# Will this change to a Trainium2 kernel pass its check?

The kernel runs 3 model parts in a row (unet, mamba780, pythia1b) on the 8 cores of one Trainium2 chip. It is written with Tile and Bass and kept as a source tree under src/, which a build step joins into one file. The check builds it, runs it in the instruction-level simulator with the race detector on, and compares the outputs with a reference. The source before the change passes.

## The change

~~~diff
--- a/src/common/order.py
+++ b/src/common/order.py
@@ -38,9 +38,12 @@
     def open(self, name):
         counts = self.sets[self.turn % SETS]
         self.turn += 1
-        done, s = {}, Section(counts)
+        done, s, nc = {}, Section(counts), self.tc.nc
         with self.tc.tile_critical(name=name, done=done):
             yield s
+            for c, engine in zip(counts, (nc.tensor, nc.scalar, nc.vector, nc.gpsimd)):
+                if c.n in c.early and c.tensors:
+                    c.up(engine.nop())
             for c in counts:
                 for n, tensors in sorted({**c.early, **({c.n: c.early.get(c.n, []) + c.tensors} if c.n else {})}.items()):
                     done[(c.sem, n)] = views(tensors)
--- a/src/mamba/prep.py
+++ b/src/mamba/prep.py
@@ -42,19 +42,20 @@
                         line.up(V.tensor_scalar(out=h[:, t, :], in0=src, scalar1=gain, scalar2=None, op0=ALU.mult))
                     else:
                         line.up(A.activation(out=h[:, t, :], in_=src, func=ACT.Copy, scale=gain))
-                    line.done(h)
+            if b >= 3:
+                line.done(h)
         s.pool.hold(V)
         for i in range(3):
             s.dve.hold(T, s.dve.up(V.tensor_scalar(out=dg[:, i, :], in0=a["eye"][:, :], scalar1=rs[:, i : i + 1], scalar2=None, op0=ALU.mult)))
             ins = T.matmul(a.bank[SCALE][:, 128 * i : 128 * i + 128], lhsT=a["ones32"][:, :], rhs=dg[:, i, :], start=True, stop=True)
         s.pe.hold(V, s.pe.up(ins))
         s.dve.up(V.tensor_copy(out=R[:, :], in_=a.bank[SCALE][:, 0:POS]))
+        s.dve.done(R, rs)
         s.pe.hold(V, kept)
         tail = a.half(RES)[:, 0:320].rearrange("p (c t) -> p c t", t=32)
         s.dve.up(V.tensor_copy(out=res[:, 0:10, :], in_=tail[:, :, 8:32]))
         s.dve.up(V.tensor_copy(out=res[:, 10:12, :], in_=tail[:, 0:2, 8:32]))
-        s.pool.owns(rs)
-        s.dve.owns(R, dg, rs, res, a["eye"], junk, ss)
+        s.dve.owns(dg, res, a["eye"], junk, ss)
         s.pe.owns(dg, a["ones32"])
         s.all_own(*y0, col, ident, *a.bank[0:7])
 def wrap(k):
--- a/src/mamba/rows.py
+++ b/src/mamba/rows.py
@@ -30,5 +30,6 @@
             s.dve.up(V.scalar_tensor_tensor(
                 out=y1s[:, i, :], in0=total[:, i, :], scalar=tot[:, 24 + i : 25 + i], in1=y0[:, bass.ds(pid * GROUP, GROUP)], op0=ALU.mult, op1=ALU.add))
             s.dve.owns(y0)
-        s.dve.owns(tot, total, y1s)
+        s.dve.done(y1s)
+        s.dve.owns(tot, total)
 
--- a/src/mamba/tail.py
+++ b/src/mamba/tail.py
@@ -25,8 +25,8 @@
         s.pe.hold(V, s.pe.up(ins))
         s.dve.up(V.tensor_copy(out=pay[:, 0:N], in_=bank[:, 0:N]))
         s.dve.up(V.tensor_copy(out=squares(pay[:, :]), in_=bank[:, N : N + SQ]))
+        s.dve.done(pay)
         s.pe.owns(y2, yg, wo, ones)
-        s.dve.owns(pay)
         s.all_own(bank)
 def finish(k, fill):
     nc, a = k.nc, k.arena
@@ -51,7 +51,8 @@
         s.dve.up(V.tensor_tensor(out=xp[:, 0:12, :], in0=mid[:, :, :], in1=res[:, :, :], op=ALU.add))
         s.dve.chain(V)
         s.dve.up(V.tensor_copy(out=xp[:, 12:16, :], in_=xp[:, 0:4, :]))
+        s.dve.done(xp)
         s.pe.owns(a["ident"])
-        s.dve.owns(xp, mid, res)
+        s.dve.owns(mid, res)
         s.all_own(pays, tot, bank)
 
--- a/src/pythia/attend.py
+++ b/src/pythia/attend.py
@@ -56,8 +56,9 @@
         s.dve.chain(V)
         s.pe.hold(V, mixed)
         up(V.tensor_tensor(out=mix[:, :, :], in0=t[:, :, :], in1=out[:, 0 : PART * B].rearrange("p (n b) -> p n b", b=B), op=ALU.add))
+        s.dve.done(mix)
         fill(s, 2)
         s.pe.owns(q, keys, v, a["one"], a["eye"], ident, ones)
-        s.dve.owns(q, key, a["py.vn"], t, mix, ident)
+        s.dve.owns(q, key, a["py.vn"], t, ident)
         s.all_own(kq, sT, nm, tot, e, p, pT, dg, score, line, turned, new, out)
 
--- a/src/pythia/finish.py
+++ b/src/pythia/finish.py
@@ -20,9 +20,10 @@
             e, line = (A, s.act) if h else (V, s.dve)
             s.pe.hold(e, done)
             line.up((A.copy if h else V.tensor_copy)(out=rows[:, 1024 * h : 1024 * h + 1024], in_=half[0:B, :]))
+            line.done(rows)
         s.pe.owns(ident, every)
-        s.act.owns(rows, a.bank[TURN[1]])
-        s.dve.owns(rows, a["py.xb"], a.bank[TURN[0]])
+        s.act.owns(a.bank[TURN[1]])
+        s.dve.owns(a["py.xb"], a.bank[TURN[0]])
         s.pe.owns(*(a.bank[b] for b in TURN))
         s.all_own(y, bank)
 
--- a/src/pythia/mlp.py
+++ b/src/pythia/mlp.py
@@ -21,9 +21,10 @@
         s.dve.up(V.tensor_tensor(out=pre[:, :, :], in0=bank[:, 0 : UP * B].rearrange("p (n b) -> p n b", b=B), in1=bias, op=ALU.add))
         s.dve.hold(A)
         s.act.up(A.activation(out=hid[:, :, :], in_=pre[:, :, :], func=ACT.Gelu_apprx_tanh))
+        s.act.done(hid)
         s.pe.owns(w, hm, bank)
         s.dve.owns(pre, bank, a["py.col"])
-        s.act.owns(pre, hid)
+        s.act.owns(pre)
 def outputs(k):
     nc, a = k.nc, k.arena
     T, V, mix, hid, wo, wd, part = nc.tensor, nc.vector, a["py.mix"], a["py.hid"], a["py.wo"], [a["py.wdown0"], a["py.wdown1"]], a["py.part"]
@@ -37,6 +38,7 @@
                 ins = T.matmul(out, lhsT=wo[:, t, cols], rhs=mix[:, t, :], start=False, stop=t == PART - 1)
         s.pe.hold(V, s.pe.up(ins))
         s.dve.up(V.tensor_copy(out=part[:, :, :].rearrange("p n b -> p (n b)"), in_=bank[:, 0 : IN * B]))
+        s.dve.done(part)
         s.pe.owns(mix, hid, wo, *wd, bank)
-        s.dve.owns(part, bank)
+        s.dve.owns(bank)
 
--- a/src/pythia/norm.py
+++ b/src/pythia/norm.py
@@ -37,14 +37,16 @@
         s.pool.up(P.tensor_tensor(out=cm[:, :, :], in0=c[:, :, :], in1=over("g_m"), op=ALU.mult))
         s.pool.chain(P)
         s.pool.up(P.tensor_tensor(out=hm[:, :, :], in0=cm[:, :, :], in1=over("b_m"), op=ALU.add))
+        s.pool.done(hm)
         s.dve.chain(V)
         up(V.tensor_tensor(out=xb[:, :, :], in0=c[:, :, :], in1=over("g_a"), op=ALU.mult))
         s.dve.chain(V)
         up(V.tensor_tensor(out=ha[:, :, :], in0=xb[:, :, :], in1=over("b_a"), op=ALU.add))
+        s.dve.done(ha)
         s.pe.owns(xp, x2, ones, bank)
         s.act.owns(var, bank)
-        s.pool.owns(col, c, cm, hm)
-        s.dve.owns(xp, x2, mean, var, c, xb, ha, col, bank)
+        s.pool.owns(col, c, cm)
+        s.dve.owns(xp, x2, mean, var, c, xb, col, bank)
 def residual(k):
     nc, a = k.nc, k.arena
     P, xb, col = nc.gpsimd, a["py.xb"], a["py.col"]
--- a/src/pythia/qkv.py
+++ b/src/pythia/qkv.py
@@ -24,16 +24,18 @@
         turned = s.pe.up(T.matmul(a.bank[ROPE[0]][:, 0:B], lhsT=rope[:, :], rhs=q[:, 0, :], start=True, stop=True))
         s.pe.hold(A, turned)
         s.act.up(A.copy(out=q[:, 0, :], in_=a.bank[ROPE[0]][:, 0:B]))
+        s.act.done(q)
         s.dve.hold(T)
         turned = s.pe.up(T.matmul(a.bank[ROPE[1]][:, 0:B], lhsT=rope[:, :], rhs=key[:, 0, :], start=True, stop=True))
         s.pe.hold(V, turned)
         s.dve.up(V.tensor_copy(out=key[:, 0, :], in_=a.bank[ROPE[1]][:, 0:B]))
+        s.dve.done(key)
         s.pe.hold(V, project(a["py.wv"], VAL))
         for n in range(PART):
             bias = at("b_v")[0] + n
             s.dve.up(V.tensor_scalar(out=vn[:, n, :], in0=a.bank[VAL][:, B * n : B * n + B], scalar1=col[:, bias : bias + 1], scalar2=None, op0=ALU.add))
         s.pe.owns(ha, a["py.wq"], a["py.wk"], a["py.wv"], rope)
-        s.act.owns(a["py.bq"], q, a.bank[Q], a.bank[ROPE[0]])
-        s.dve.owns(col, key, vn, a.bank[K], a.bank[VAL], a.bank[ROPE[1]])
-        s.pe.owns(q, key, *(a.bank[b] for b in (Q, K, VAL) + ROPE))
+        s.act.owns(a["py.bq"], a.bank[Q], a.bank[ROPE[0]])
+        s.dve.owns(col, vn, a.bank[K], a.bank[VAL], a.bank[ROPE[1]])
+        s.pe.owns(*(a.bank[b] for b in (Q, K, VAL) + ROPE))
 
~~~

## Review

In src/common/order.py the change adds, at the end of a section, a nop increment to each of the pe, act, dve and pool counts whose last value is in early and which owns tensors; elsewhere it turns many owns entries into done entries. This read is to find how Section, up, done, owns, hold and early are defined in that file.

~~~text
$ cat -n src/common/order.py | sed -n '1,80p'
1	from contextlib import contextmanager
2	SETS = 6
3	LINES = ("pe", "act", "dve", "pool", "aux")
4	def views(tensors):
5	    return [t[:] for t in {t.name: t for t in tensors}.values()]
6	class Count:
7	    def __init__(self, tc, name):
8	        self.sem, self.n, self.tensors, self.early = tc.alloc_semaphore(name), 0, [], {}
9	    def up(self, ins, by=1):
10	        ins.then_inc(self.sem, by)
11	        self.n += by
12	        return self.n
13	    def hold(self, engine, n=None):
14	        n = self.n if n is None else n
15	        if n > 0:
16	            engine.wait_ge(self.sem, n)
17	    def owns(self, *tensors):
18	        self.tensors += tensors
19	    def done(self, *tensors):
20	        self.early.setdefault(self.n, []).extend(tensors)
21	    def chain(self, engine):
22	        self.hold(engine)
23	class Section:
24	    def __init__(self, counts):
25	        for c in counts:
26	            c.n, c.tensors, c.early = 0, [], {}
27	        self.pe, self.act, self.dve, self.pool, self.aux = counts
28	        self.rows, self.values, self.sums = [], [], []
29	    def all_own(self, *tensors):
30	        for c in (self.pe, self.act, self.dve, self.pool, self.aux):
31	            if c.n:
32	                c.owns(*tensors)
33	class Sections:
34	    def __init__(self, tc):
35	        self.tc, self.turn = tc, 0
36	        self.sets = [[Count(tc, f"{line}{i}") for line in LINES] for i in range(SETS)]
37	    @contextmanager
38	    def open(self, name):
39	        counts = self.sets[self.turn % SETS]
40	        self.turn += 1
41	        done, s = {}, Section(counts)
42	        with self.tc.tile_critical(name=name, done=done):
43	            yield s
44	            for c in counts:
45	                for n, tensors in sorted({**c.early, **({c.n: c.early.get(c.n, []) + c.tensors} if c.n else {})}.items()):
46	                    done[(c.sem, n)] = views(tensors)
~~~

The read shows up adds then_inc on one semaphore per line and done files tensors under the current count. The nop raises the final count, so the release of owned tensors moves to the nop. This search is to list the places in src/ that call done or open a section: which sections use early release before the change?

~~~text
$ grep -rnE '\.done\(|sections?\.open\(|\.open\(' src
src/mamba/tail.py:16:    with k.sections.open("ma.partial") as s:
src/mamba/tail.py:35:    with k.sections.open("ma.finish") as s:
src/mamba/project.py:13:    with k.sections.open("ma.project") as s:
src/mamba/project.py:67:        s.pe.done(wu)
src/mamba/setup.py:10:    with k.sections.open("ma.heads") as s:
src/mamba/setup.py:27:    with k.sections.open("ma.blank") as s:
src/mamba/rows.py:22:    s.pe.done(yg, wo)
src/mamba/rows.py:23:    s.act.done(part)
src/mamba/rows.py:27:    with k.sections.open("ma.y1") as s:
src/mamba/prep.py:13:    with k.sections.open("ma.prep") as s:
src/mamba/prep.py:45:                    line.done(h)
src/mamba/prep.py:61:    with k.sections.open("ma.wrap") as s:
src/pythia/norm.py:15:    with k.sections.open("py.norm") as s:
src/pythia/norm.py:52:    with k.sections.open("py.residual") as s:
src/pythia/mlp.py:31:    with k.sections.open("py.outputs") as s:
src/pythia/setup.py:8:    with k.sections.open("py.blank") as s:
src/pythia/setup.py:18:    with k.sections.open("py.rope") as s:
src/pythia/setup.py:32:    with k.sections.open(f"py.keys{first}") as s:
src/pythia/finish.py:8:    with k.sections.open("py.finish") as s:
src/pythia/attend.py:13:    with k.sections.open("py.attend") as s:
src/pythia/qkv.py:10:    with k.sections.open("py.qkv") as s:
src/common/warm.py:2:    with k.sections.open(name) as s:
src/common/consts.py:27:    with k.sections.open("consts") as s:
src/common/consts.py:44:    with k.sections.open("consts.scan") as s:
src/common/columns.py:4:    with k.sections.open(name) as s:
src/unet/norm.py:52:                s.act.done(hs)
src/unet/norm.py:56:                dve.done(hs)
src/unet/norm.py:62:    with k.sections.open("un.norm1") as s:
src/unet/setup.py:5:    with k.sections.open("un.pads") as s:
src/unet/setup.py:15:    with k.sections.open("un.columns") as s:
src/unet/setup.py:25:    with k.sections.open("un.spread") as s:
src/unet/setup.py:40:    with k.sections.open("un.cut") as s:
src/unet/conv.py:10:    with k.sections.open(name) as s:
src/unet/attend.py:14:    with k.sections.open("un.attend") as s:
src/unet/attend.py:72:            s.dve.done(out)
src/unet/out.py:7:    with k.sections.open("un.out") as s:
src/unet/out.py:19:            s.dve.done(a[f"un.y0s{i}"])
~~~

The src search lists the sections and the existing early releases. This search is to find which pages under docs/ describe tile_critical, done and nop: does a nop's semaphore increment wait for earlier work of its engine?

~~~text
$ grep -rnE 'done=|\bnop\b|tile_critical\(' docs
(library or docs, not printed)
~~~

The docs search pointed to docs/trainium-docs/memories/02-psum.md lines 210 to 214, which say a trailing nop is a sequencer instruction and no completion signal, and to programming-models/02-tile.md lines 118 to 165. This read is to find the rules of done there.

~~~text
$ cat -n docs/trainium-docs/programming-models/02-tile.md | sed -n '116,172p'
(library or docs, not printed)
~~~

The hazards so far are a nop increment that precedes the end of the last engine instruction, and tensors released under too low a count. This read is to find the full rule about nop increments in the PSUM page.

~~~text
$ cat -n docs/trainium-docs/memories/02-psum.md | sed -n '204,220p'
(library or docs, not printed)
~~~

02-tile.md lines 118 to 172 say the kernel must list true values; 02-psum.md lines 210 to 214 say a nop can increment ahead of earlier engine work, so a listed count n may be met by the nop. This read is to find in src/mamba/prep.py which engine reads or writes rs, R and h, at which counts, and where the moved done calls fall.

~~~text
$ cat -n src/mamba/prep.py | sed -n '1,75p'
1	from concourse import mybir
2	from src.common.norm import rsqrt
3	from src.mamba.config import CH, EPS, POS
4	from src.mamba.plan import G_A
5	ALU = mybir.AluOpType
6	ACT = mybir.ActivationFunctionType
7	RES, SCALE = 5, 6
8	CUT = 768
9	def run(k):
10	    nc, a = k.nc, k.arena
11	    T, A, V = nc.tensor, nc.scalar, nc.vector
12	    y0, h, ss, rs, R, dg, junk, col, res, ident = [a[f"y0.{i}"] for i in range(3)], *(a["ma." + n] for n in ("h", "ss", "rs", "R", "dg", "junk", "col", "res")), a["ident"]
13	    with k.sections.open("ma.prep") as s:
14	        for i in range(3):
15	            s.act.chain(A)
16	            s.act.up(A.activation(out=junk[:, 0:CUT], in_=y0[i][:, 0:CUT], func=ACT.Square, accum_out=ss[:, i, 0:1]))
17	            s.act.chain(A)
18	            s.act.up(A.activation(out=junk[:, 0:256], in_=y0[i][:, 0:256], func=ACT.Square, accum_out=ss[:, i, 1:2]))
19	            x = y0[i][:, CUT:1280]
20	            s.dve.chain(V)
21	            s.dve.up(V.scalar_tensor_tensor(out=junk[:, CUT:1280], in0=x, scalar=1.0, in1=x, op0=ALU.mult, op1=ALU.mult, accum_out=ss[:, i, 2:3]))
22	            for c in range(10):
23	                at = 384 * (c % 2) + 128 * i
24	                ins = T.transpose(out=a.half(c // 2)[:, at : at + 128], in_=y0[i][:, 128 * c : 128 * c + 128], identity=ident[:, :])
25	        turned = s.pe.up(ins)
26	        for c in range(10):
27	            ins = T.transpose(out=a.half(RES)[:, 32 * c : 32 * c + 32], in_=y0[2][96:128, 128 * c : 128 * c + 128], identity=ident[96:128, 96:128])
28	        kept = s.pe.up(ins)
29	        s.act.hold(V)
30	        s.dve.chain(V)
31	        s.dve.up(V.tensor_reduce(out=rs[:, :], in_=ss[:, :, :], axis=mybir.AxisListType.X, op=ALU.add))
32	        s.dve.hold(nc.gpsimd)
33	        rsqrt(k, s, rs[:, :], rs[:, :], EPS, 1.0 / CH)
34	        for b in (0, 1, 2, 3, 4):
35	            e, line = (V, s.dve) if b % 2 else (A, s.act)
36	            s.pe.hold(e, turned)
37	            for c in (2 * b, 2 * b + 1):
38	                src = a.half(b)[:, 384 * (c % 2) : 384 * (c % 2) + POS]
39	                for t in (c, c + 10) if c < 2 else (c,):
40	                    gain = col[:, G_A + t : G_A + t + 1]
41	                    if b % 2:
42	                        line.up(V.tensor_scalar(out=h[:, t, :], in0=src, scalar1=gain, scalar2=None, op0=ALU.mult))
43	                    else:
44	                        line.up(A.activation(out=h[:, t, :], in_=src, func=ACT.Copy, scale=gain))
45	                    line.done(h)
46	        s.pool.hold(V)
47	        for i in range(3):
48	            s.dve.hold(T, s.dve.up(V.tensor_scalar(out=dg[:, i, :], in0=a["eye"][:, :], scalar1=rs[:, i : i + 1], scalar2=None, op0=ALU.mult)))
49	            ins = T.matmul(a.bank[SCALE][:, 128 * i : 128 * i + 128], lhsT=a["ones32"][:, :], rhs=dg[:, i, :], start=True, stop=True)
50	        s.pe.hold(V, s.pe.up(ins))
51	        s.dve.up(V.tensor_copy(out=R[:, :], in_=a.bank[SCALE][:, 0:POS]))
52	        s.pe.hold(V, kept)
53	        tail = a.half(RES)[:, 0:320].rearrange("p (c t) -> p c t", t=32)
54	        s.dve.up(V.tensor_copy(out=res[:, 0:10, :], in_=tail[:, :, 8:32]))
55	        s.dve.up(V.tensor_copy(out=res[:, 10:12, :], in_=tail[:, 0:2, 8:32]))
56	        s.pool.owns(rs)
57	        s.dve.owns(R, dg, rs, res, a["eye"], junk, ss)
58	        s.pe.owns(dg, a["ones32"])
59	        s.all_own(*y0, col, ident, *a.bank[0:7])
60	def wrap(k):
61	    with k.sections.open("ma.wrap") as s:
62	        for i in range(3):
63	            y0 = k.arena[f"y0.{i}"]
64	            s.pool.up(k.nc.gpsimd.tensor_copy(out=y0[:, 1280:1536], in_=y0[:, 0:256]))
65	            s.pool.owns(y0)
~~~

This read is to find in src/pythia/qkv.py who reads and writes q, key and vn before and after the new done calls.

~~~text
$ cat -n src/pythia/qkv.py | sed -n '1,45p'
1	from concourse import mybir
2	from src.pythia.config import B, IN, PART, SCALE
3	from src.pythia.plan import at
4	ALU = mybir.AluOpType
5	ACT = mybir.ActivationFunctionType
6	Q, K, VAL, ROPE = 0, 1, 2, (3, 4)
7	def run(k):
8	    nc, a = k.nc, k.arena
9	    T, A, V, ha, q, key, vn, rope, col = nc.tensor, nc.scalar, nc.vector, a["py.ha"], a["py.q"], a["py.k"], a["py.vn"], a["rope"], a["py.col"]
10	    with k.sections.open("py.qkv") as s:
11	        def project(w, bank):
12	            for n in range(PART):
13	                for t in range(IN):
14	                    ins = T.matmul(a.bank[bank][:, B * n : B * n + B], lhsT=w[:, t, 128 * n : 128 * n + 128], rhs=ha[:, t, :], start=t == 0, stop=t == IN - 1)
15	            return s.pe.up(ins)
16	        s.pe.hold(A, project(a["py.wq"], Q))
17	        for n in range(PART):
18	            s.act.up(A.activation(out=q[:, n, :], in_=a.bank[Q][:, B * n : B * n + B], func=ACT.Identity, bias=a["py.bq"][:, n : n + 1], scale=SCALE))
19	        s.pe.hold(V, project(a["py.wk"], K))
20	        for n in range(PART):
21	            bias = at("b_k")[0] + n
22	            s.dve.up(V.tensor_scalar(out=key[:, n, :], in0=a.bank[K][:, B * n : B * n + B], scalar1=col[:, bias : bias + 1], scalar2=None, op0=ALU.add))
23	        s.act.hold(T)
24	        turned = s.pe.up(T.matmul(a.bank[ROPE[0]][:, 0:B], lhsT=rope[:, :], rhs=q[:, 0, :], start=True, stop=True))
25	        s.pe.hold(A, turned)
26	        s.act.up(A.copy(out=q[:, 0, :], in_=a.bank[ROPE[0]][:, 0:B]))
27	        s.dve.hold(T)
28	        turned = s.pe.up(T.matmul(a.bank[ROPE[1]][:, 0:B], lhsT=rope[:, :], rhs=key[:, 0, :], start=True, stop=True))
29	        s.pe.hold(V, turned)
30	        s.dve.up(V.tensor_copy(out=key[:, 0, :], in_=a.bank[ROPE[1]][:, 0:B]))
31	        s.pe.hold(V, project(a["py.wv"], VAL))
32	        for n in range(PART):
33	            bias = at("b_v")[0] + n
34	            s.dve.up(V.tensor_scalar(out=vn[:, n, :], in0=a.bank[VAL][:, B * n : B * n + B], scalar1=col[:, bias : bias + 1], scalar2=None, op0=ALU.add))
35	        s.pe.owns(ha, a["py.wq"], a["py.wk"], a["py.wv"], rope)
36	        s.act.owns(a["py.bq"], q, a.bank[Q], a.bank[ROPE[0]])
37	        s.dve.owns(col, key, vn, a.bank[K], a.bank[VAL], a.bank[ROPE[1]])
38	        s.pe.owns(q, key, *(a.bank[b] for b in (Q, K, VAL) + ROPE))
~~~

The lines read in prep.py and qkv.py place each new done call behind its own line's last instruction on its tensors, in order, so the entries look true; the nop stays open. This search is to find how the race detector of the library treats increments: by which rule does it call a wait met by different increments a race?

~~~text
$ grep -rnE '[Rr]ace.?[Dd]etect|SemaphoreRace|semaphore race|AmbiguousSem|ambiguous.*(semaphore|increment)' lib/concourse
(library or docs, not printed)
~~~

The search pointed to lib/concourse/race_detector.pyi line 42 for SemaphoreRace. This read is to find how RaceCondition and SemaphoreRace differ in that file.

~~~text
$ cat -n lib/concourse/race_detector.pyi | sed -n '1,75p'
(library or docs, not printed)
~~~

This search is to find how the library treats a nop with then_inc behind engine work.

~~~text
$ grep -rnE 'nop(\(\))?.{0,60}(then_inc|increment|complet|in flight|dispatch|retire)' lib/concourse
(library or docs, not printed)
~~~

The search pointed to lib/concourse/hw_specs.py lines 483 to 490. This read is to find whether a nop increment is held there behind engine work.

~~~text
$ cat -n lib/concourse/hw_specs.py | sed -n '470,494p'
(library or docs, not printed)
~~~

This read is to find in src/mamba/project.py, whose section the src search listed, which engines read h and R.

~~~text
$ cat -n src/mamba/project.py | sed -n '8,75p'
8	PROJ = (0, 1)
9	def run(k):
10	    nc, a = k.nc, k.arena
11	    T, A, V, col = nc.tensor, nc.scalar, nc.vector, a["ma.col"]
12	    h, wu, wz, R, x, acc, uc, sg, link, fade = (a["ma." + n] for n in ("h", "wu", "wz", "R", "x", "acc", "uc", "sg", "link", "fade"))
13	    with k.sections.open("ma.project") as s:
14	        freed, mixed, soft, spent = [], {}, {}, []
15	        def matmuls(w, at):
16	            bank = a.bank[PROJ[len(freed) % 2]]
17	            if len(freed) >= 2:
18	                s.dve.hold(T, freed[-2])
19	            for c in range(IN):
20	                ins = T.matmul(bank[:, 0:POS], lhsT=w[:, c, at : at + 128], rhs=h[:, c, :], start=c == 0, stop=c == IN - 1)
21	            s.pe.hold(V, s.pe.up(ins))
22	            return bank[:, 0:POS]
23	        def u(m):
24	            bank, u, out, tap = matmuls(wu, 128 * m), x[:, len(mixed) % 2, :], acc[:, m, :], lambda j: col[:, plan.tap(m, j) : plan.tap(m, j) + 1]
25	            if len(mixed) >= 2:
26	                s.dve.hold(V, list(mixed.values())[-2])
27	            freed.append(s.dve.up(V.tensor_tensor(out=u, in0=bank, in1=R[:, :], op=ALU.mult)))
28	            s.dve.chain(V)
29	            s.dve.up(V.tensor_scalar(out=out, in0=u, scalar1=tap(3), scalar2=None, op0=ALU.mult))
30	            for back in (1, 2, 3):
31	                s.dve.chain(V)
32	                mixed[m] = s.dve.up(V.scalar_tensor_tensor(out=out[:, back:], in0=u[:, 0 : POS - back], scalar=tap(3 - back), in1=out[:, back:], op0=ALU.mult, op1=ALU.add))
33	        def soften(m):
34	            s.dve.hold(A, mixed[m])
35	            soft[m] = s.act.up(A.activation(out=uc[:, m, :], in_=acc[:, m, :], func=ACT.Silu))
36	        def z(m):
37	            bank = matmuls(wz, 128 * m)
38	            freed.append(s.dve.up(V.tensor_tensor(out=sg[:, m, :], in0=bank, in1=R[:, :], op=ALU.mult)))
39	            s.dve.hold(A)
40	            gated[m] = s.act.up(A.activation(out=sg[:, m, :], in_=sg[:, m, :], func=ACT.Silu))
41	        def links():
42	            s.act.hold(T, soft[GET])
43	            b0, b1 = a.bank[4], a.bank[5]
44	            s.act.hold(T, spent[-1])
45	            for i, out in enumerate((b0[:, 0:POS], b1[:, 0:256], b1[:, 256:384])):
46	                ins = T.matmul(out, lhsT=uc[:, PUT, 128 * i : 128 * i + 128], rhs=uc[:, GET, 128 * i : POS], start=True, stop=True)
47	            s.pe.hold(V, s.pe.up(ins))
48	            s.dve.up(V.tensor_copy(out=link[:, 0:384], in_=b0[:, 0:384]))
49	            s.dve.up(V.tensor_copy(out=link[:, 384:768], in_=b1[:, 0:384]))
50	            s.dve.chain(V)
51	            for head in range(6):
52	                faded[head] = s.dve.up(V.tensor_tensor(out=fade[:, head, :], in0=fade[:, head, :], in1=link[:, :], op=ALU.mult))
53	        gated, faded = {}, {}
54	        preload(k, SOFTPLUS)
55	        ready = decay.steps(k, s)
56	        preload(k, EXP)
57	        u(PUT)
58	        ready = decay.sums(k, s, ready)
59	        u(GET)
60	        u(0)
61	        decay.spread(k, s, 0, ready, spent)
62	        decay.spread(k, s, 1, ready, spent)
63	        u(1)
64	        decay.spread(k, s, 2, ready, spent)
65	        decay.spread(k, s, 3, ready, spent)
66	        u(2)
67	        s.pe.done(wu)
68	        decay.spread(k, s, 4, ready, spent)
69	        decay.spread(k, s, 5, ready, spent)
70	        preload(k, SILU)
71	        soften(PUT)
72	        soften(GET)
73	        soften(0)
74	        z(0)
75	        links()
~~~

hw_specs.py lines 481 to 491 hold a nop's update behind an outstanding sequencer write and do not mention a hold behind engine work; the project.py lines show h and R read by TensorE and VectorE. The open question is how the detector treats the nop's early increment on a count that done lists.

## Verdict

1. The change files h, R, rs, y1s, pay, xp, mix, rows, hid, part, hm, ha, q and key under done. In src/common/order.py a nop then increments the count when its last value is in early and tensors are owned, so owned tensors wait for n+1.
2. Before, the last real instruction carried the largest count and its increment came at completion.
3. Early entries: in prep.py the R copy follows s.pool.hold(V), which covers rs; h is filed after b = 3 (VectorE) and b = 4 (ScalarE), each line's last write of h. In qkv.py q and key are filed after their last copies, which wait for the TensorE reads. These values are true without the nop.
4. Slots, banks and deadlock: no new placement appears, and the nop waits for no tensor in these lines, so a cycle is unlikely.
5. The nop weighs most. The PSUM page says that, unless strict ordering is forced, the sequencer waits only until earlier instructions are dispatched to the engine, not until they complete. In prep.py ScalarE, the nop can supply count n while the last activation (line 44) runs; a reader of h waits for n. The same holds for q. Count n+1 needs both increments and is sound.
6. A wait for n can be met by different increments, unordered between sequencer and engine. The detector likely names it a semaphore race; a plain data race stays open as the second reading.

Forecast: semaphore race.

## The check

~~~text
tile_stack_unet_mamba780_pythia1b.py: 43 modules, 1683 lines
E   concourse.bass_interp.WorkerRaceCondition: Worker process crashed during simulation: 1 (exit code 1), 2 (exit code 1), 3 (exit code 1), 4 (exit code 1), 6 (exit code 1), 7 (exit code 1)
E   Worker 1 raised bass_rust.SemaphoreRace: Activation (I-413) increments semaphore 117:act3 from 4 to 5 and is not ordered after Pool (I-4595)'s wait for it >= 1, which can be met by Activation (I-409) (incremented it to 1) and also by this update: on hardware the wait may pass after either.
E   (The other workers' errors are in this exception's `raised`, and on stderr.)
1 failed
~~~

## Finding the cause

The check names Activation I-413 raising act3 from 4 to 5 unordered with a Pool wait for it at 1 or more, likely the nop. This search is to find in check.log which instructions I-413, I-409 and I-4595 are.

~~~text
$ grep -rnE 'I-413\b|I-409\b|I-4595\b|SemaphoreRace' check.log
29:bass_rust.SemaphoreRace: Activation (I-413) increments semaphore 117:act3 from 4 to 5 and is not ordered after Pool (I-4595)'s wait for it >= 1, which can be met by Activation (I-409) (incremented it to 1) and also by this update: on hardware the wait may pass after either.
43:bass_rust.SemaphoreRace: Activation (I-413) increments semaphore 117:act3 from 4 to 5 and is not ordered after Pool (I-4595)'s wait for it >= 1, which can be met by Activation (I-409) (incremented it to 1) and also by this update: on hardware the wait may pass after either.
57:bass_rust.SemaphoreRace: Activation (I-413) increments semaphore 117:act3 from 4 to 5 and is not ordered after Pool (I-4595)'s wait for it >= 1, which can be met by Activation (I-409) (incremented it to 1) and also by this update: on hardware the wait may pass after either.
71:bass_rust.SemaphoreRace: Activation (I-413) increments semaphore 117:act3 from 4 to 5 and is not ordered after Pool (I-4595)'s wait for it >= 1, which can be met by Activation (I-409) (incremented it to 1) and also by this update: on hardware the wait may pass after either.
85:bass_rust.SemaphoreRace: Activation (I-413) increments semaphore 117:act3 from 4 to 5 and is not ordered after Pool (I-4595)'s wait for it >= 1, which can be met by Activation (I-409) (incremented it to 1) and also by this update: on hardware the wait may pass after either.
99:bass_rust.SemaphoreRace: Activation (I-413) increments semaphore 117:act3 from 4 to 5 and is not ordered after Pool (I-4595)'s wait for it >= 1, which can be met by Activation (I-409) (incremented it to 1) and also by this update: on hardware the wait may pass after either.
114:E   Worker 1 raised bass_rust.SemaphoreRace: Activation (I-413) increments semaphore 117:act3 from 4 to 5 and is not ordered after Pool (I-4595)'s wait for it >= 1, which can be met by Activation (I-409) (incremented it to 1) and also by this update: on hardware the wait may pass after either.
~~~

The instruction names are being searched in check.log. This read is to find which act increments src/unet/norm.py makes and where s.act.done(hs) lies, as a candidate for the section with counts 1 to 5 on act3.

~~~text
$ cat -n src/unet/norm.py | sed -n '8,80p'
8	def turn(k, s, src, i):
9	    nc, st = k.nc, k.arena["un.st"]
10	    s.dve.hold(nc.tensor)
11	    for j in (0, 1):
12	        half = k.arena.half(TURN[j])
13	        ins = nc.tensor.transpose(out=half[0:HALF, 128 * i : 128 * i + 128], in_=src[:, i, j::2], identity=k.arena["ident"][:, :])
14	    s.pe.hold(nc.vector, s.pe.up(ins))
15	    for j in (0, 1):
16	        s.dve.up(nc.vector.bn_stats(out=st[:, 2 * i + j, :], in_=k.arena.half(TURN[j])[0:HALF, 128 * i : 128 * i + 128]))
17	def apply(k, s, which, n, silu):
18	    nc, a = k.nc, k.arena
19	    st, mv, gm, ga, var, A, B = (a["un." + n] for n in ("st", "mv", "gm", "ga", "var", "A", "B"))
20	    gain, bias = a[f"un.g{which}"], a[f"un.b{which}"]
21	    T = [a.half(b) for b in TURN]
22	    dve, V, P = s.dve, nc.vector, nc.gpsimd
23	    dve.chain(V)
24	    dve.up(V.bn_aggr(out=mv[:, :], in_=st[:, :, :].rearrange("p a b -> p (a b)")))
25	    dve.chain(V)
26	    mean = mv[:, 0:1]
27	    dve.up(V.scalar_tensor_tensor(out=mv[:, 1:2], in0=mean, scalar=mean, in1=mv[:, 1:2], op0=ALU.mult, op1=ALU.add))
28	    dve.hold(nc.tensor)
29	    mix = a.bank[MIX]
30	    s.pe.up(nc.tensor.matmul(mix[0:HALF, 0:2], lhsT=a["gmix"][:, :], rhs=mv[:, :], start=True, stop=True))
31	    s.pe.hold(V)
32	    dve.up(V.tensor_copy(out=gm[:, :], in_=mix[0:HALF, 0:2]))
33	    dve.chain(V)
34	    mean = gm[:, 0:1]
35	    dve.up(V.scalar_tensor_tensor(out=var[:, :], in0=mean, scalar=mean, in1=gm[:, 1:2], op0=ALU.mult, op1=ALU.subtract, reverse1=True))
36	    dve.hold(P)
37	    rsqrt(k, s, var[:, :], var[:, :], EPS)
38	    dve.up(V.tensor_scalar(out=ga[:, :], in0=gain[:, :], scalar1=mean, scalar2=None, op0=ALU.mult))
39	    dve.chain(V)
40	    s.pool.hold(V)
41	    dve.up(V.tensor_scalar(out=A[:, :], in0=gain[:, :], scalar1=var[:, 0:1], scalar2=None, op0=ALU.mult))
42	    dve.up(V.scalar_tensor_tensor(out=B[:, :], in0=ga[:, :], scalar=var[:, 0:1], in1=bias[:, :], op0=ALU.mult, op1=ALU.subtract, reverse1=True))
43	    ready = dve.n
44	    dve.hold(nc.scalar, ready)
45	    for b, h in enumerate("ab"):
46	        for j in (0, 1):
47	            hs, src = a[f"un.hs{n}{h}{j}"], T[j][0:HALF, 255 * b : 255 * b + 257]
48	            out = hs[:, 1 - b : SIDE - b]
49	            if silu or j == 0:
50	                func = ACT.Silu if silu else ACT.Identity
51	                s.act.up(nc.scalar.activation(out=out, in_=src, func=func, bias=B[:, j : j + 1], scale=A[:, j : j + 1]))
52	                s.act.done(hs)
53	            else:
54	                dve.hold(V, ready)
55	                dve.up(V.tensor_scalar(out=out, in0=src, scalar1=A[:, j : j + 1], scalar2=B[:, j : j + 1], op0=ALU.mult, op1=ALU.add))
56	                dve.done(hs)
57	    s.all_own(A, B, a.bank[TURN[0]], a.bank[TURN[1]])
58	    s.pool.owns(var)
59	    dve.owns(st, mv, gm, ga, var, gain, bias, a.bank[MIX])
60	    s.pe.owns(mv, a["gmix"], a["ident"], a.bank[MIX])
61	def first(k, x, n):
62	    with k.sections.open("un.norm1") as s:
63	        preload(k, SILU)
64	        for i in range(4):
65	            turn(k, s, x, i)
66	        apply(k, s, 1, n, True)
67	        s.pe.owns(x)
~~~

Lines of src/unet/norm.py are being read for act counts. This search is to list in src/ the waits of the pool queue on an act count, and the places that file act entries early.

~~~text
$ grep -rnE 'act\.hold\((P|nc\.gpsimd|k\.nc\.gpsimd|gpsimd)|act\.done|line\.done|dve\.done\(hs' src
src/mamba/rows.py:23:    s.act.done(part)
src/mamba/prep.py:46:                line.done(h)
src/pythia/mlp.py:24:        s.act.done(hid)
src/pythia/finish.py:23:            line.done(rows)
src/pythia/qkv.py:27:        s.act.done(q)
src/unet/norm.py:52:                s.act.done(hs)
src/unet/norm.py:56:                dve.done(hs)
~~~

The act waits of the pool queue are being searched. This read is to find the changed order.py lines as they stand in src/ now, for the exact text of the nop block.

~~~text
$ cat -n src/common/order.py | sed -n '33,52p'
33	class Sections:
34	    def __init__(self, tc):
35	        self.tc, self.turn = tc, 0
36	        self.sets = [[Count(tc, f"{line}{i}") for line in LINES] for i in range(SETS)]
37	    @contextmanager
38	    def open(self, name):
39	        counts = self.sets[self.turn % SETS]
40	        self.turn += 1
41	        done, s, nc = {}, Section(counts), self.tc.nc
42	        with self.tc.tile_critical(name=name, done=done):
43	            yield s
44	            for c, engine in zip(counts, (nc.tensor, nc.scalar, nc.vector, nc.gpsimd)):
45	                if c.n in c.early and c.tensors:
46	                    c.up(engine.nop())
47	            for c in counts:
48	                for n, tensors in sorted({**c.early, **({c.n: c.early.get(c.n, []) + c.tensors} if c.n else {})}.items()):
49	                    done[(c.sem, n)] = views(tensors)
~~~

check.log prints act3 from 4 to 5, and src/unet/norm.py lines 45 to 52 with silu give four activations and done(hs) at each, so the nop of order.py line 46 is the likely fifth. Does the kernel pass once no nop raises a listed count?

The message names I-413, raising act3 from 4 to 5, and a Pool wait for act3 >= 1 met by I-409. In un.norm1, src/unet/norm.py lines 45 to 52 make four activations with an increment each and file each hs under its own count, 1 to 4. In src/common/order.py, lines 44 to 46 of the change then add a nop with a fifth increment; I-413 is likely that nop. Unless strict ordering is forced, the sequencer can run it once the activations are dispatched, so its increment may land before theirs, and a wait for hs at count 1 can pass before the first activation has finished. Without the nop, each increment is posted when its activation completes, in order, and the owned tensors are finished at the last real count too.

~~~diff
--- a/src/common/order.py
+++ b/src/common/order.py
@@ -38,12 +38,9 @@
     def open(self, name):
         counts = self.sets[self.turn % SETS]
         self.turn += 1
-        done, s, nc = {}, Section(counts), self.tc.nc
+        done, s = {}, Section(counts)
         with self.tc.tile_critical(name=name, done=done):
             yield s
-            for c, engine in zip(counts, (nc.tensor, nc.scalar, nc.vector, nc.gpsimd)):
-                if c.n in c.early and c.tensors:
-                    c.up(engine.nop())
             for c in counts:
                 for n, tensors in sorted({**c.early, **({c.n: c.early.get(c.n, []) + c.tensors} if c.n else {})}.items()):
                     done[(c.sem, n)] = views(tensors)
~~~

The semaphore race on act3 disappears, since each increment of that count is then posted by a completing activation. The moved done entries stay, with the owned tensors at the last real count. The kernel likely passes; a missed reader of an early entry would show as a data race.

~~~text
tile_stack_unet_mamba780_pythia1b.py: 43 modules, 1680 lines
Relative error of output 0 in the simulator: 3.511e-03
Relative error of output 1 in the simulator: 5.358e-03
Relative error of output 2 in the simulator: 5.969e-03
1 passed
~~~

The fix was run again with one part left out at a time (lines of the changed kernel):
- src/common/order.py:41: not needed, the check passes without it.
- src/common/order.py:44: needed, the last part left.

What is left of the fix, which passes:

~~~diff
--- a/src/common/order.py
+++ b/src/common/order.py
@@ -41,9 +41,6 @@
         done, s, nc = {}, Section(counts), self.tc.nc
         with self.tc.tile_critical(name=name, done=done):
             yield s
-            for c, engine in zip(counts, (nc.tensor, nc.scalar, nc.vector, nc.gpsimd)):
-                if c.n in c.early and c.tensors:
-                    c.up(engine.nop())
             for c in counts:
                 for n, tensors in sorted({**c.early, **({c.n: c.early.get(c.n, []) + c.tensors} if c.n else {})}.items()):
                     done[(c.sem, n)] = views(tensors)
~~~

## Why

In src/common/order.py the change appends a nop that increments a count (pe, act, dve or pool) whose last value stands in `early` and which owns tensors. The SemaphoreRace names Activation I-413, raising act3 from 4 to 5, not ordered after a Pool wait for act3 >= 1 that I-409 can also meet. docs/trainium-docs/memories/02-psum.md says that, unless strict ordering is forced, a nop waits for earlier instructions to be dispatched, not completed, so its increment can come first. That I-413 is this nop, and un.norm1 in src/unet/norm.py the section, is likely but not printed. With only the nop block taken out, the check passes, the new `done` entries kept.

In these runs, the kernel raced on act3 with trailing nop increments on counts that had early `done` entries, and passed without those nops, before the change and after the cut.

Read before the verdict: src/common/order.py:1-80, docs/trainium-docs/programming-models/02-tile.md:116-172, docs/trainium-docs/memories/02-psum.md:204-220, src/mamba/prep.py:1-75, src/pythia/qkv.py:1-45, lib/concourse/race_detector.pyi:1-75, lib/concourse/hw_specs.py:470-494, src/mamba/project.py:8-75.
